# Will this change to a Trainium2 kernel pass its check?

The kernel runs 3 model parts in a row (wan, longf, mobilellm) on the 8 cores of one Trainium2 chip. It is written with Tile and Bass and kept as a source tree under src/, which a build step joins into one file. The check builds it, runs it in the instruction-level simulator with the race detector on, and compares the outputs with a reference. The source before the change passes.

## The change

~~~diff
--- a/src/common/consts.py
+++ b/src/common/consts.py
@@ -20,7 +20,7 @@
         table[even + 1, 1, even] = -1.0
         table[even, 1, even + 1] = 1.0
         self.stage = arena["tables"]
-        fetch(ctx, nc.scalar, "tables", [(self.stage[:], nc.inline_tensor(table, name="pair_tables")[:, :, :])], [self.stage])
+        fetch(ctx, nc.sync, "tables", [(self.stage[:], nc.inline_tensor(table, name="pair_tables")[:, :, :])], [self.stage])
         self.ident, self.turn, self.ones = arena["ident"], arena["turn"], arena["ones"]
         nc.gpsimd.memset(self.ones[:], 1.0)
         self.nc, self.values, self.known = nc, arena["values"], {}
--- a/src/common/order.py
+++ b/src/common/order.py
@@ -5,19 +5,22 @@
 def chain(*stages):
     for s in stages:
         yield from s
-def weave(main, other, lag=0, rate=1.0):
-    owed, step = 0.0, 0
-    for _ in main:
-        step += 1
-        if step > lag:
-            owed += rate
-        while owed >= 1.0 and next(other, other) is not other:
-            owed -= 1.0
+def first(n, stage):
+    for _ in range(n):
+        next(stage, None)
         yield
-    yield from other
-def once(work, *args):
-    work(*args)
-    yield
+def along(main, *lanes):
+    owed = [0.0] * len(lanes)
+    for step, _ in enumerate(main):
+        for n, (stage, first, rate) in enumerate(lanes):
+            if step >= first:
+                owed[n] += rate
+            while owed[n] >= 1.0:
+                owed[n] -= 1.0
+                next(stage, None)
+        yield
+    for stage, _, _ in lanes:
+        yield from stage
 def pipeline(n, *steps):
     for i in range(n + max(skew for skew, _ in steps)):
         for skew, work in steps:
--- a/src/common/stream.py
+++ b/src/common/stream.py
@@ -1,7 +1,7 @@
 from src.common.arena import Buf
 from src.common.types import BF16
 SLOT = 4608
-SLOTS = 10
+SLOTS = 9
 def ring_buf(stages):
     return Buf("ring", (128, SLOT), BF16, stages[0], stages[-1], copies=SLOTS)
 class Load:
--- a/src/schedule.py
+++ b/src/schedule.py
@@ -34,17 +34,17 @@
         drain(wan_output.rows(ctx))
         y0 = wan_output.send(ctx, holds[0])
         longf.run(ctx, handed[0])
-        ctx.net.land(y0, nc.sync)
-        ctx.net.retire("y0", nc.sync)
         longf_output.rows(ctx)
         h = mobilellm_handover.columns(ctx)
         mobilellm_handover.rows(ctx)
         y1 = longf_output.send(ctx, holds[1])
+        ctx.stream.ahead(99)
+        ctx.net.land(y0, nc.sync)
+        store(ctx, outs[0][:, :], holds[0][:, :])
+        ctx.net.land(y1, nc.sync)
+        store(ctx, outs[1][:, :], holds[1][:, :])
         mobilellm.run(ctx, h)
-        ctx.net.land(y1, nc.sync)
-    store(ctx, outs[0][:, :], holds[0][:, :])
-    store(ctx, outs[1][:, :], holds[1][:, :])
-    mobilellm.store_rows(ctx)
+        mobilellm.store_rows(ctx)
     for name in list(ctx.net.open):
         ctx.net.retire(name, nc.sync)
 
--- a/src/wan/attention.py
+++ b/src/wan/attention.py
@@ -5,26 +5,29 @@
 from src.common.vectors import wide
 from src.wan.config import HEADS, T
 S, TR, AV = (4, 6), (3,), (2,)
-def attend(ctx, t, keys, values, mix):
+def attend(ctx, keys, values, mix):
     nc, a, vec = ctx.nc, ctx.arena, ctx.vecs["wan"]
     q, rq, ps, p, pT, st, out = a["qT"], a["rq"], {}, {}, {}, {}, {}
-    def scores(i):
-        ps[i] = ctx.banks.take(S, (128, 1024), F32)
+    def scores(u):
+        t, i = divmod(u, HEADS)
+        ps[u] = ctx.banks.take(S, (128, 1024), F32)
         for b, k in enumerate(keys):
-            nc.tensor.matmul(ps[i][:, T * b:T * b + T], q[:, i, 128 * t:128 * t + 128], k[:, i, :], start=True, stop=True)
-    def weights(i):
-        p[i], st[i] = a.next("p"), a.next("st")
-        exponents(ctx, ps[i][:], p[i][:], st[i], rq[:, t:t + 1])
-    def turn(i):
-        divide(ctx, p[i][:], st[i])
-        pT[i] = a.next("pT")
-        flip(ctx, TR, p[i][:], [(128 * b, 128) for b in range(8)], pT[i][:], nc.vector.tensor_copy if i % 3 == 2 else nc.scalar.copy)
-    def sums(i):
+            nc.tensor.matmul(ps[u][:, T * b:T * b + T], q[:, i, 128 * t:128 * t + 128], k[:, i, :], start=True, stop=True)
+    def weights(u):
+        t = u // HEADS
+        p[u], st[u] = a.next("p"), a.next("st")
+        exponents(ctx, ps[u][:], p[u][:], st[u], rq[:, t:t + 1])
+    def turn(u):
+        divide(ctx, p[u][:], st[u])
+        pT[u] = a.next("pT")
+        flip(ctx, TR, p[u][:], [(128 * b, 128) for b in range(8)], pT[u][:], nc.vector.tensor_copy if u % 3 == 2 else nc.scalar.copy)
+    def sums(u):
+        t, i = divmod(u, HEADS)
         g, j = divmod(i, 4)
         if j == 0:
             out[g] = ctx.banks.take(AV, (128, 4, 128), F32)
-        accumulate(nc, out[g][:, j, :], [(v[:, 128 * i:128 * i + 128], pT[i][:, b, :]) for b, v in enumerate(values)])
+        accumulate(nc, out[g][:, j, :], [(v[:, 128 * i:128 * i + 128], pT[u][:, b, :]) for b, v in enumerate(values)])
         if i in (3, 5):
-            nc.vector.tensor_add(mix[:, 4 * g:4 * g + j + 1, :], out[g][:, 0:j + 1, :], wide(vec.col("b_v", 4 * g, j + 1), 128))
-    yield from pipeline(HEADS, (0, scores), (1, weights), (2, turn), (3, sums))
+            nc.vector.tensor_add(mix[t][:, 4 * g:4 * g + j + 1, :], out[g][:, 0:j + 1, :], wide(vec.col("b_v", 4 * g, j + 1), 128))
+    yield from pipeline(2 * HEADS, (0, scores), (1, weights), (2, turn), (3, sums))
 
--- a/src/wan/cross.py
+++ b/src/wan/cross.py
@@ -18,12 +18,12 @@
             w = ctx.stream.get(f"w_cq.{i // 3}", shape=(12, 384))
             at = 128 * (i % 3)
             accumulate(nc, ps[:, j, :], [(w[:, k, at:at + 128], xb[:, k, :]) for k in range(KT)])
-            if j % 2:
+            if j == 1 and g == 0:
                 yield
         rows = slice(4 * g, 4 * g + n)
         nc.vector.tensor_add(cq[:, rows, :], ps[:], wide(vec.col("b_cq", 4 * g, n), 128))
         nc.scalar.activation(sq[:, rows, :], cq[:, rows, :], ACT.Square)
-    yield
+        yield
     ctx.sums[t] = row_sums(ctx, ACC, f"cq{t}", sq, stat, stat_in, [slice(0, 128)])
     yield
 def attend(ctx, t, cq, stat, stat_in, rc, mix):
--- a/src/wan/layer.py
+++ b/src/wan/layer.py
@@ -1,16 +1,14 @@
-from src.common.order import chain, drain, weave
+from src.common.order import along, chain, drain, first
 from src.wan import attention, cross, ffn, ln1, mod, output, proj, reduce, start
 from src.wan.config import HEADS, T
 from src.wan.proj import TURN
 def begin(ctx, fetch_more):
     a = ctx.arena
+    start.inputs(ctx)
     ctx.stream.ahead(3)
-    start.inputs(ctx)
-    ctx.stream.ahead(2)
     start.vectors(ctx)
-    ctx.stream.ahead(4)
+    ctx.stream.ahead(6)
     start.memory_rows(ctx)
-    ctx.stream.ahead(1)
     fetch_more()
     ctx.consts.cast()
     mod.condition(ctx)
@@ -62,19 +60,22 @@
     ctx.q_sums = proj.row_sums(ctx, TURN, "q", sq, a["qstat"], a["qstat_in"], [slice(0, 128), slice(128, 256)])
     ctx.arrivals += ctx.net.forward(ctx.v_sent)
     yield
-def source(ctx):
+def source_keys(ctx):
     a, vec = ctx.arena, ctx.vecs["wan"]
     yield from start.memory(ctx)
     sq, pairs = a.next("sq"), []
     yield from proj.heads(ctx, "w_ck", lambda k: a["memT"][:, k, :], lambda i: a["gg"][:, i:i + 1], lambda i: a["bg"][:, 12 + i:13 + i],
                           lambda i: vec.col("b_ck", i), sq, lambda j, xg: pairs.append(xg))
     t = proj.post_key_sums(ctx, "mstat", sq, "mstat", "mstat_in")
-    yield from proj.values(ctx, "w_cv", lambda t, k: a["memT"][:, k, 128 * t:128 * t + 128], a["cv"])
+    yield
     rk = a.next("rk")
     proj.key_scale(ctx, "mstat", t, "mstat", "mstat_in", rk)
     for j in range(3):
         cross.source_keys(ctx, pairs[j], rk, j)
     yield
+def source_values(ctx):
+    a = ctx.arena
+    yield from proj.values(ctx, "w_cv", lambda t, k: a["memT"][:, k, 128 * t:128 * t + 128], a["cv"])
 def before_attention(ctx, res):
     proj.query_scale(ctx, "q", ctx.q_sums, ctx.arena["qstat"], ctx.arena["qstat_in"], ctx.arena["rq"])
     yield
@@ -88,29 +89,27 @@
     k = keys(ctx)
     for _ in range(HEADS + 2):
         next(k)
-    drain(weave(values(ctx), k, lag=0), queries(ctx))
-    drain(weave(source(ctx), chain(before_attention(ctx, res), prepare), lag=2))
+    drain(along(values(ctx), (k, 0, 1)), queries(ctx))
+    ck, cv = source_keys(ctx), source_values(ctx)
+    drain(along(ck, (before_attention(ctx, res), 2, 1), (prepare, 3, 1)))
     for t in ctx.arrivals:
         net.land(t, nc.tensor)
     k_tiles = [a["k_own"], *ctx.k_in]
     v_rows = [v[:, t, :] for v in (a["v_own"], *ctx.v_in) for t in range(2)]
     mix, xb, cq, stat, stat_in, rc = ([a.next(n) for _ in range(2)] for n in ("mixT", "xb", "cqT", "cstat", "cstat_in", "rc"))
-    drain(attention.attend(ctx, 0, k_tiles, v_rows, mix[0]))
-    drain(weave(attention.attend(ctx, 1, k_tiles, v_rows, mix[1]),
-                chain(reduce.attention_out(ctx, 0, "w_o", mix[0], res[0], xb[0], 2, "in_o"),
-                      cross.queries(ctx, 0, xb[0], cq[0], stat[0], stat_in[0]), reduce.add_bias(ctx, res[0], 2)), rate=1.7))
+    out = [reduce.attention_out(ctx, t, "w_o", mix[t], res[t], xb[t], 2, "in_o") for t in range(2)]
+    query = [cross.queries(ctx, t, xb[t], cq[t], stat[t], stat_in[t]) for t in range(2)]
+    drain(along(attention.attend(ctx, k_tiles, v_rows, mix), (first(2, cv), 2, 0.5), (out[0], 9, 1), (cv, 12, 1)))
     for name in ("k_near", "k_far", "k_hop", "v_near", "v_far", "v_hop"):
-        net.retire(name, nc.vector)
-    mix[0] = a.next("mixT")
-    drain(weave(cross.attend(ctx, 0, cq[0], stat[0], stat_in[0], rc[0], mix[0]),
-                reduce.attention_out(ctx, 1, "w_o", mix[1], res[1], xb[1], 2, "in_o")))
-    xb2 = [a.next("xb") for _ in range(2)]
-    drain(weave(reduce.attention_out(ctx, 0, "w_co", mix[0], res[0], xb2[0], None, "in_co"),
-                chain(cross.queries(ctx, 1, xb[1], cq[1], stat[1], stat_in[1]), reduce.add_bias(ctx, res[1], 2)), lag=2))
-    mix[1] = a.next("mixT")
-    drain(weave(cross.attend(ctx, 1, cq[1], stat[1], stat_in[1], rc[1], mix[1]), ffn.norm(ctx, 0, res[0], xb2[0])))
-    drain(weave(reduce.attention_out(ctx, 1, "w_co", mix[1], res[1], xb2[1], None, "in_co"), ffn.up(ctx, range(0, 9), 0), lag=2, rate=1.5))
-    drain(weave(ffn.norm(ctx, 1, res[1], xb2[1]), reduce.add_bias(ctx, res[0], 1)), ffn.up(ctx, range(0, 9), 1),
+        net.retire(name, nc.sync)
+    mix2, xb2 = [a.next("mixT") for _ in range(2)], [a.next("xb") for _ in range(2)]
+    seek = [cross.attend(ctx, t, cq[t], stat[t], stat_in[t], rc[t], mix2[t]) for t in range(2)]
+    out2 = [reduce.attention_out(ctx, t, "w_co", mix2[t], res[t], xb2[t], None, "in_co") for t in range(2)]
+    drain(query[0], along(seek[0], (chain(reduce.add_bias(ctx, res[0], 2), out[1]), 0, 1)))
+    drain(along(out2[0], (chain(query[1], reduce.add_bias(ctx, res[1], 2)), 2, 1)))
+    drain(along(seek[1], (ffn.norm(ctx, 0, res[0], xb2[0]), 0, 1)))
+    drain(along(out2[1], (ffn.up(ctx, range(0, 9), 0), 2, 1.5)))
+    drain(along(ffn.norm(ctx, 1, res[1], xb2[1]), (reduce.add_bias(ctx, res[0], 1), 0, 1)), ffn.up(ctx, range(0, 9), 1),
           reduce.add_bias(ctx, res[1], 1), ffn.up(ctx, range(9, 18)))
     drain(ffn.down(ctx, res, half_done))
 
--- a/src/wan/ln1.py
+++ b/src/wan/ln1.py
@@ -9,7 +9,7 @@
     x, n, mv, nT = a["x_rows"], a["n_rows"], a["mv"], a["nT"]
     row_stats(ctx, mv[:, t, :], a["bn"][:, t], x[:, t, :], EPS)
     nc.vector.tensor_scalar(n[:, t, :], x[:, t, :], mv[:, t, 0:1], mv[:, t, 1:2], op0=ALU.subtract, op1=ALU.mult)
-    rows_to_cols(ctx, RING, n[:, t], KT, lambda k0, m, ps: nc.scalar.copy(nT[:, t, k0:k0 + m, :], ps[:, :, :]), 6)
+    rows_to_cols(ctx, RING, n[:, t], KT, lambda k0, m, ps: nc.vector.tensor_copy(nT[:, t, k0:k0 + m, :], ps[:, :, :]), 6)
 def residual(ctx, t, res):
     nc = ctx.nc
     rows_to_cols(ctx, RING, ctx.arena["x_rows"][:, t], KT, lambda k0, m, ps: nc.scalar.copy(res[:, k0:k0 + m, :], ps[:, :, :]), 6)
--- a/src/wan/plan.py
+++ b/src/wan/plan.py
@@ -15,7 +15,7 @@
         Buf("x_rows", (128, 2, 1536), BF16, s, "w_mod"), Buf("n_rows", (128, 2, 1536), BF16, s, "w_mod"),
         Buf("bn", (128, 2, 3, 6), F32, s, s), Buf("mv", (128, 2, 2), F32, s, s),
         Buf("nT", (128, 2, KT, 128), BF16, s, "w_mod"),
-        Buf("mem_rows", (128, 2, 1536), BF16, s, "w_mem"), Buf("memT", (128, KT, MEM), BF16, "w_kv", "w_mem"),
+        Buf("mem_rows", (128, 2, 1536), BF16, s, "w_mem"), Buf("memT", (128, KT, MEM), BF16, "w_mem", "w_att"),
         Buf("xres", (128, KT, 128), F32, s, "w_down", copies=2),
         Buf("hT", (128, 2, KT, 128), BF16, "w_mod", "w_q"),
         Buf("cs_rows", (128, 2, 2, 64), BF16, s, "w_mod"), Buf("cs_twice", (128, 2, 2, 128), BF16, s, "w_mod"),
@@ -48,7 +48,7 @@
         Buf("h2T", (128, 2, KT, 128), BF16, "w_ln2", "w_up"),
         Buf("hid", (128, UP_TILES, T), BF16, "w_up", "w_down"),
         Buf("x3T", (128, KT, T), BF16, "w_down", "w_out"), Buf("x3b", (128, 8, 6, 32), BF16, "w_down", "l_qkv"),
-        Buf("y_rows", (128, 2, 1536), BF16, "w_out", "l_out"),
+        Buf("y_rows", (128, 2, 1536), BF16, "w_out", "m_out"),
     ]
 def loads(ins):
     out = []
--- a/src/wan/proj.py
+++ b/src/wan/proj.py
@@ -25,7 +25,7 @@
     nc, a = ctx.nc, ctx.arena
     cos, sin = (a[n][:].unsqueeze(1).broadcast_to([128, 2, T]) for n in ("cosT", "sinT"))
     t1, t2 = a.next("t1"), a.next("t1")
-    nc.gpsimd.tensor_mul(t1[:], xg[:], cos)
+    nc.vector.tensor_mul(t1[:], xg[:], cos)
     ps = ctx.banks.take(TURN, (128, 2, T), F32)
     for j in range(2):
         nc.tensor.matmul(ps[:, j, :], ctx.consts.turn[:], xg[:, j, :], start=True, stop=True)
--- a/src/wan/start.py
+++ b/src/wan/start.py
@@ -5,15 +5,15 @@
 RING = (4, 5, 6, 7)
 def inputs(ctx):
     nc, a, ins = ctx.nc, ctx.arena, ctx.ins
-    fetch(ctx, nc.scalar, "cond", [(a["cond_rows"][:], ins["wan_cond"].rearrange("o (t p) -> (o t) p", p=128))], [a["cond_rows"]])
+    fetch(ctx, nc.sync, "cond", [(a["cond_rows"][:], ins["wan_cond"].rearrange("o (t p) -> (o t) p", p=128))], [a["cond_rows"]])
     x = a["x_rows"]
     fetch(ctx, nc.scalar, "x", [(x[:, t, :], ins["wan_x"][128 * t:128 * t + 128, :]) for t in range(2)], [x])
     ctx.vecs["b_mod"] = Vectors(ctx, "b_", [("b_mod", ins["wan_b_mod"])], nc.scalar)
 def vectors(ctx):
     names = ["b_q", "b_k", "b_ck", "g_qn", "g_kn", "g_ckn", "g_cqn", "b_cq", "b_v", "b_cv", "b_o", "b_co", "b_down", "b_up"]
-    ctx.vecs["wan"] = Vectors(ctx, "w_", [(n, ctx.ins["wan_" + n]) for n in names], ctx.nc.sync)
+    ctx.vecs["wan"] = Vectors(ctx, "w_", [(n, ctx.ins["wan_" + n]) for n in names], ctx.nc.scalar)
     a = ctx.arena
-    fetch(ctx, ctx.nc.sync, "cs", [(a["cs_rows"][:, i], ctx.ins[n].rearrange("(t p) e -> p t e", p=128)) for i, n in enumerate(("wan_cos", "wan_sin"))], [a["cs_rows"]])
+    fetch(ctx, ctx.nc.scalar, "cs", [(a["cs_rows"][:, i], ctx.ins[n].rearrange("(t p) e -> p t e", p=128)) for i, n in enumerate(("wan_cos", "wan_sin"))], [a["cs_rows"]])
 def products(ctx):
     nc, a, v = ctx.nc, ctx.arena, ctx.vecs["wan"]
     v.turn(RING)
~~~

## Review

The diff cuts SLOTS from 10 to 9 in src/common/stream.py and adds ctx.stream.ahead(99) in src/schedule.py. How do ahead and get take ring slots, and which engine issues the loads?

~~~text
$ cat -n src/common/stream.py | sed -n '1,60p'
1	from src.common.arena import Buf
2	from src.common.types import BF16
3	SLOT = 4608
4	SLOTS = 10
5	def ring_buf(stages):
6	    return Buf("ring", (128, SLOT), BF16, stages[0], stages[-1], copies=SLOTS)
7	class Load:
8	    def __init__(self, name, *parts):
9	        self.name, self.parts = name, parts
10	    def issue(self, tc, slot, sem):
11	        with tc.tile_critical(done={(sem, 16 * len(self.parts)): [slot]}):
12	            for where, cols, src in self.parts:
13	                dst = view(slot, *where)
14	                tc.nc.sync.dma_start(out=dst if cols is None else dst[:, :, cols], in_=src).then_inc(sem, 16)
15	class Stream:
16	    def __init__(self, tc, arena, loads):
17	        self.tc, self.arena, self.loads = tc, arena, list(loads)
18	        self.issued, self.slots = 0, {}
19	        self.sems = [tc.alloc_semaphore(f"ring{i}") for i in range(SLOTS)]
20	    def ahead(self, n=1):
21	        for _ in range(min(n, len(self.loads) - self.issued)):
22	            load, slot = self.loads[self.issued], self.arena.next("ring")
23	            load.issue(self.tc, slot, self.sems[self.issued % SLOTS])
24	            self.issued += 1
25	            self.slots[load.name] = slot
26	    def get(self, name, off=0, parts=128, shape=None):
27	        while name not in self.slots:
28	            self.ahead()
29	        return view(self.slots[name], off, parts, shape)
30	def view(slot, off, parts, shape):
31	    n = 1
32	    for d in shape:
33	        n *= d
34	    assert off + n <= SLOT, (off, shape)
35	    flat = slot[0:parts, off:off + n]
36	    return flat if len(shape) == 1 else flat.rearrange("p (a b) -> p a b", a=shape[0])
37	def tall(src, cols):
38	    return src.rearrange("(k p) n -> p k n", p=128)[:, :, cols]
~~~

Stream.ahead takes arena.next("ring") per load and queues its DMA on nc.sync, line 14, capped by the remaining loads, line 21. With SLOTS at 9, ahead(99) is safe only for few remaining loads. From the src/schedule.py hunk: where do the load list and the store order stand?

~~~text
$ cat -n src/schedule.py | sed -n '1,60p'
1	from src.common import consts
2	from src.common.arena import Arena, Banks
3	from src.common.context import Ctx
4	from src.common.exchange import Net
5	from src.common.order import chain, drain
6	from src.common.rank0 import store
7	from src.common.stream import Stream, ring_buf
8	from src.common.types import BF16
9	from src.longf import handover as longf_handover
10	from src.longf import layer as longf
11	from src.longf import output as longf_output
12	from src.longf import plan as longf_plan
13	from src.longf import start as longf_start
14	from src.mobilellm import handover as mobilellm_handover
15	from src.mobilellm import layer as mobilellm
16	from src.mobilellm import plan as mobilellm_plan
17	from src.mobilellm import start as mobilellm_start
18	from src.wan import layer as wan
19	from src.wan import output as wan_output
20	from src.wan import plan as wan_plan
21	def run(tc, ins, outs, sbuf, psum):
22	    nc = tc.nc
23	    stages = wan_plan.STAGES + longf_plan.STAGES + mobilellm_plan.STAGES
24	    arena = Arena(sbuf, [ring_buf(stages), *consts.bufs(stages), *wan_plan.bufs(), *longf_plan.bufs(stages[0]), *mobilellm_plan.bufs(stages[0])], stages)
25	    ctx = Ctx(nc, tc, ins, outs, arena, Banks(psum))
26	    ctx.net, ctx.rank = Net(tc), nc.partition_id()
27	    ctx.stream = Stream(tc, arena, wan_plan.loads(ins) + longf_plan.loads(ins) + mobilellm_plan.loads(ins))
28	    holds = [nc.dram_tensor(f"y{i}_hold", shape, BF16) for i, shape in enumerate(([1024, 1536], [640, 768]))]
29	    with tc.manual_schedule():
30	        ctx.consts = consts.Consts(ctx)
31	        handed = []
32	        wan.run(ctx, lambda: (longf_start.fetches(ctx), mobilellm_start.fetches(ctx)),
33	                chain(longf.prepare(ctx), mobilellm.prepare(ctx)), lambda: handed.append(longf_handover.send(ctx)))
34	        drain(wan_output.rows(ctx))
35	        y0 = wan_output.send(ctx, holds[0])
36	        longf.run(ctx, handed[0])
37	        ctx.net.land(y0, nc.sync)
38	        ctx.net.retire("y0", nc.sync)
39	        longf_output.rows(ctx)
40	        h = mobilellm_handover.columns(ctx)
41	        mobilellm_handover.rows(ctx)
42	        y1 = longf_output.send(ctx, holds[1])
43	        mobilellm.run(ctx, h)
44	        ctx.net.land(y1, nc.sync)
45	    store(ctx, outs[0][:, :], holds[0][:, :])
46	    store(ctx, outs[1][:, :], holds[1][:, :])
47	    mobilellm.store_rows(ctx)
48	    for name in list(ctx.net.open):
49	        ctx.net.retire(name, nc.sync)
~~~

Line 27 joins wan, longf and mobilellm loads into one list; the new ahead(99) comes after y1 is sent and before mobilellm.run, so the remaining loads are likely mobilellm's. From mobilellm_plan.loads at line 27: how many loads does that plan hold and in which order?

~~~text
$ cat -n src/mobilellm/plan.py | sed -n '1,60p'
1	from src.common.arena import Buf
2	from src.common.stream import Load, tall
3	from src.common.types import BF16, F32
4	from src.mobilellm.config import D, FF_TILES, HEADS, KEYS, KT, KV_WIDTH, SEEN, T
5	STAGES = ["m_in", "m_qkv", "m_att", "m_o", "m_norm", "m_ff", "m_down", "m_out"]
6	def bufs(start):
7	    return [
8	        Buf("m_vrows", (18, 128), BF16, start, "w_mem"), Buf("m_vcols", (128, 18), F32, start, "m_norm"),
9	        Buf("m_edge", (128, 3), F32, start, "w_mem"), Buf("m_mask", (128, KEYS), BF16, start, "m_att"),
10	        Buf("m_cs", (128, 2, 32), BF16, start, "m_qkv"),
11	        Buf("l_yb", (128, 5, 6, 32), BF16, "l_out", "m_att"),
12	        Buf("m_in", (128, 4, 6, 32), BF16, "w_kv", "m_in"), Buf("m_rows", (128, SEEN), BF16, "w_kv", "m_o"),
13	        Buf("m_sq", (128, 4, 6, 32), BF16, "m_in", "m_in"), Buf("m_rstd", (128, T), F32, "m_in", "m_in"),
14	        Buf("m_u", (128, 6, T), BF16, "m_in", "m_in"), Buf("m_hT", (128, KT, T), BF16, "m_in", "m_ff"),
15	        Buf("m_t1", (128, 12, 64), F32, "m_qkv", "m_qkv"), Buf("m_t2", (128, 12, 64), F32, "m_qkv", "m_qkv"),
16	        Buf("m_qk", (128, 12, 64), BF16, "m_qkv", "m_qkv"),
17	        Buf("m_q", (128, HEADS, T), BF16, start, "m_att"),
18	        Buf("m_kv", (128, KV_WIDTH), BF16, start, "m_att"), Buf("m_kv_in", (128, KV_WIDTH), BF16, "w_kv", "m_att", copies=3),
19	        Buf("m_p", (128, KEYS), BF16, "m_att", "m_att", copies=3), Buf("m_pT", (128, 4, 3, T), BF16, "m_att", "m_att", copies=2),
20	        Buf("m_st", (128, 4), F32, "m_att", "m_att", copies=6),
21	        Buf("m_mix", (128, 5, T), BF16, "m_att", "m_o"),
22	        Buf("m_part", (128, 1, 384), BF16, "m_o", "m_down", copies=3),
23	        Buf("m_in_o", (128, 1, 384), BF16, "l_down", "m_o", copies=3), Buf("m_in_d", (128, 1, 384), BF16, "m_o", "m_down", copies=3),
24	        Buf("m_x1", (128, D), F32, "m_o", "m_out"), Buf("m_n", (128, D), BF16, "m_norm", "m_norm"),
25	        Buf("m_ss", (128, 2), F32, "m_norm", "m_norm"),
26	        Buf("m_gate", (128, 4, T), BF16, "m_ff", "m_ff", copies=2), Buf("m_hid", (128, FF_TILES, T), BF16, "m_ff", "m_down"),
27	        Buf("m_y", (128, D), BF16, "m_out", "m_out"), Buf("m_hold", (128, 4, D), BF16, "m_att", "m_out"),
28	    ]
29	def loads(ins):
30	    w = {n: ins["mobilellm_w_" + n] for n in ("q", "k", "v", "o", "gate", "up", "down")}
31	    b = (0, 128, (9, 448))
32	    out = [
33	        Load("m_q", ((0, 128, (9, 512)), None, tall(w["q"], slice(0, 512)))),
34	        Load("m_qkv", (b, slice(0, 64), tall(w["q"], slice(512, 576))), (b, slice(64, 256), tall(w["k"], slice(0, 192))),
35	             (b, slice(256, 448), tall(w["v"], slice(0, 192)))),
36	        Load("m_o", ((0, 128, (4, D)), None, tall(w["o"][0:512, :], slice(0, D)))),
37	        Load("m_o_last", ((0, 64, (D,)), None, w["o"][512:576, :])),
38	    ]
39	    for c in range(3):
40	        for n in ("gate", "up"):
41	            out.append(Load(f"m_{n}.{c}", ((0, 128, (9, 512)), None, tall(w[n], slice(512 * c, 512 * c + 512)))))
42	    for c in range(3):
43	        out.append(Load(f"m_down.{c}", ((0, 128, (12, 384)), None, tall(w["down"], slice(384 * c, 384 * c + 384)))))
44	    return out
~~~

mobilellm_plan.loads holds 4 loads at lines 33 to 37, 6 from lines 39 to 41 and 3 from lines 42 to 43, 13 against 9 slots, so ahead(99) could retake m_q's slot before its reader. From stream.ahead and stream.get: where in src are they called, and which loads are read in mobilellm?

~~~text
$ grep -rnE 'stream\.(ahead|get)\(|stream\.slots|def next|def __getitem__' src
src/wan/proj.py:9:        w = ctx.stream.get(f"{weight}.{i // 3}", shape=(12, 384))
src/wan/proj.py:62:        w = ctx.stream.get(f"{weight}.{c}", shape=(12, 384))
src/wan/reduce.py:13:            w, at = ctx.stream.get(f"{weight}.{m // 6}", shape=(6, 768)), 128 * (m % 6)
src/wan/cross.py:18:            w = ctx.stream.get(f"w_cq.{i // 3}", shape=(12, 384))
src/wan/layer.py:7:    ctx.stream.ahead(3)
src/wan/layer.py:9:    ctx.stream.ahead(2)
src/wan/layer.py:11:    ctx.stream.ahead(4)
src/wan/layer.py:13:    ctx.stream.ahead(1)
src/wan/mod.py:16:        w = ctx.stream.get(f"w_mod.{c}", shape=(12, 384))
src/wan/ffn.py:36:        w = ctx.stream.get(f"w_up.{m // 3}", shape=(12, n))
src/wan/ffn.py:52:        w, last = ctx.stream.get(slot, shape=(17, 256)), ctx.stream.get(slot, 17 * 256, 64, (256,))
src/mobilellm/sublayer.py:13:    w, last = ctx.stream.get("m_o", shape=(4, D)), ctx.stream.get("m_o_last", 0, 64, (D,))
src/mobilellm/sublayer.py:48:            w = ctx.stream.get(f"m_{n}.{c}", shape=(9, 512))
src/mobilellm/sublayer.py:57:        w = ctx.stream.get(f"m_down.{c}", shape=(12, 384))
src/mobilellm/qkv.py:18:    wa, wb = ctx.stream.get("m_q", shape=(9, 512)), ctx.stream.get("m_qkv", shape=(9, 448))
src/common/arena.py:44:    def __getitem__(self, name):
src/common/arena.py:48:    def next(self, name):
src/longf/sublayer.py:33:    w = ctx.stream.get("l_vo", 2304, shape=(3, 768))
src/longf/sublayer.py:40:        w, at = ctx.stream.get(f"l_up.{m // 6}", shape=(6, 768)), 128 * (m % 6)
src/longf/sublayer.py:45:        w, at = ctx.stream.get(f"l_down.{m // 3}", shape=(12, 384)), 128 * (m % 3)
src/longf/qkv.py:8:    wq, wk = (ctx.stream.get("l_qk", off, shape=(6, 384)) for off in (0, 2304))
src/longf/qkv.py:9:    wv = ctx.stream.get("l_vo", shape=(6, 384))
~~~

The grep shows ahead called in src/wan/layer.py at four lines; get at src/mobilellm/qkv.py:18 reads m_q and m_qkv, and src/mobilellm/sublayer.py:13 reads m_o. Is a ring slot retaken by arena.next at line 48 in any case?

~~~text
$ cat -n src/common/arena.py | sed -n '1,80p'
1	from dataclasses import dataclass
2	from concourse import bass, mybir
3	BANK = 2048
4	LIMIT = 212_800
5	@dataclass(frozen=True)
6	class Buf:
7	    name: str
8	    shape: tuple
9	    dtype: object
10	    first: str
11	    last: str
12	    copies: int = 1
13	    @property
14	    def slot_bytes(self):
15	        n = 1
16	        for d in self.shape[1:]:
17	            n *= d
18	        return -(-n * mybir.dt.size(self.dtype) // 32) * 32
19	    @property
20	    def bytes(self):
21	        return self.slot_bytes * self.copies
22	def place(bufs, stages):
23	    at = {s: i for i, s in enumerate(stages)}
24	    span = {b.name: (at[b.first], at[b.last]) for b in bufs}
25	    placed = {}
26	    for b in sorted(bufs, key=lambda b: -b.bytes * (1 + span[b.name][1] - span[b.name][0])):
27	        lo, hi = span[b.name]
28	        assert lo <= hi, b.name
29	        taken = sorted((placed[o.name], placed[o.name] + o.bytes) for o in bufs
30	                       if o.name in placed and span[o.name][0] <= hi and lo <= span[o.name][1])
31	        off = 0
32	        for a, z in taken:
33	            if off + b.bytes <= a:
34	                break
35	            off = max(off, z)
36	        assert off + b.bytes <= LIMIT, f"SBUF plan: no room for {b.name}"
37	        placed[b.name] = off
38	    return placed
39	class Arena:
40	    def __init__(self, pool, bufs, stages):
41	        self.pool, self.bufs = pool, {b.name: b for b in bufs}
42	        assert len(self.bufs) == len(bufs), "two buffers of one name"
43	        self.offsets, self.made, self.turn = place(bufs, stages), {}, {}
44	    def __getitem__(self, name):
45	        if name not in self.made:
46	            self.made[name] = self.next(name)
47	        return self.made[name]
48	    def next(self, name):
49	        b = self.bufs[name]
50	        turn = self.turn[name] = self.turn.get(name, -1) + 1
51	        off = self.offsets[name] + b.slot_bytes * (turn % b.copies)
52	        return self.pool.tile(list(b.shape), b.dtype, name=f"{name}_{turn}", offset=off)
53	class Banks:
54	    def __init__(self, pool):
55	        self.pool, self.turn, self.count = pool, {}, 0
56	    def take(self, ring, shape, dtype):
57	        turn = self.turn[ring] = self.turn.get(ring, -1) + 1
58	        self.count += 1
59	        bank = ring[turn % len(ring)]
60	        return self.pool.tile(list(shape), dtype, name=f"ps{self.count}", offset=bank * BANK)
~~~

The grep placed the mobilellm reads of ring loads in qkv.py:18 and sublayer.py:13, 48 and 57, behind mobilellm.run of the src/schedule.py hunk. In which order does mobilellm.run reach them, and does any of them run before ahead(99), for instance from prepare?

~~~text
$ cat -n src/mobilellm/layer.py | sed -n '1,60p'
1	from src.common.exchange import Send
2	from src.common.order import drain
3	from src.common.rank0 import store
4	from src.mobilellm import attention, qkv, start, sublayer
5	from src.mobilellm.config import D
6	RING = (0, 1, 2, 3, 4, 5, 6, 7)
7	def prepare(ctx):
8	    ctx.vecs["mobilellm"].turn((4, 5, 6, 7))
9	    start.mask(ctx)
10	    yield
11	    ctx.nc.gpsimd.memset(ctx.arena["m_q"][:], 0.0)
12	    ctx.nc.gpsimd.memset(ctx.arena["m_kv"][:], 0.0)
13	    yield
14	def output(ctx, y):
15	    hold = ctx.arena["m_hold"]
16	    def table(r):
17	        g, s = divmod(r, 2)
18	        cols = slice(576 * s, 576 * s + 576)
19	        return [Send(0, hold[:, g, cols], y[:, cols], 8)]
20	    ctx.net.land(ctx.net.post("y2", table, [hold], [y]), ctx.nc.sync)
21	def store_rows(ctx):
22	    store(ctx, ctx.outs[2].rearrange("(g p) d -> p g d", p=128), ctx.arena["m_hold"][:])
23	def run(ctx, h):
24	    sent = qkv.project(ctx, h, RING)
25	    kv_tiles = [ctx.arena["m_kv"], *(t.dsts[0] for t in sent[3:]), sent[2]]
26	    for t in ctx.net.forward(sent):
27	        ctx.net.land(t, ctx.nc.tensor)
28	    for name in ("m_in", "m_rows"):
29	        ctx.net.retire(name, ctx.nc.sync)
30	    drain(attention.attend(ctx, kv_tiles))
31	    mix = ctx.arena["m_mix"]
32	    for name in ("m_kv_near", "m_kv_far", "m_kv_hop"):
33	        ctx.net.retire(name, ctx.nc.sync)
34	    x1 = sublayer.attention_out(ctx, mix)
35	    output(ctx, sublayer.feed_forward(ctx, sublayer.norm(ctx, x1), x1))
~~~

Arena.next at lines 48 to 52 makes a new tile at offset turn modulo copies without asking about readers, mobilellm.run at line 24 starts qkv.project after ahead(99), and prepare, lines 7 to 13, reads no load. How does the library order a new tile over an old one whose reader comes later in program order?

~~~text
$ grep -rnE 'overlap|released|release\(|deadlock|manual_schedule|last_use|stale' lib/concourse/tile.py
(library or docs, not printed)
~~~

The grep pointed to lib/concourse/tile.py lines 78 and 93, where pairs of hazards and slot state are described, beside lines 596 and 2147 on overlaps. It did not show the ordering yet. What does the text around line 93 say about a tile whose slot is taken before its last reader?

~~~text
$ cat -n lib/concourse/tile.py | sed -n '70,130p'
(library or docs, not printed)
~~~

Lines 70 to 130 of lib/concourse/tile.py spoke of follow logging and of an error raised for unseeded slots; they did not settle a slot retaken before its reader. From pool.tile with an offset in src/common/arena.py:52: what does docs/ say of overlapping tiles, old readers and the manual order?

~~~text
$ grep -rnE 'offset|overlap|manual_schedule|releas|still (live|read)|deadlock' docs
(library or docs, not printed)
~~~

The lines gave no rule for tiles placed by offset. Does the library text say what an access to an older tile does once a newer one holds its bytes?

~~~text
$ grep -rnE '(older|newer|earlier|later|previous|next|replaced) tile|after (its|the) (slot|bytes|tile)|same bytes|shares? bytes|tiles? (at|with|on) .{0,30}offset|use.after|dead tile' lib/concourse
(library or docs, not printed)
~~~

Those lines named no rule for the older reader, so the slot semantics stay open for now. With nine slots m_down.1 and m_down.2 retake m_o and m_o_last, so sync may halt until attention_out reads. From src/schedule.py:4 and the net calls in mobilellm.run: which engine posts, lands and retires, and do sends wait on sync?

~~~text
$ cat -n src/common/exchange.py | sed -n '1,80p'
1	from dataclasses import dataclass, field
2	from concourse.replica_groups import get_cc_xor_peer_info
3	N_ARMS = 128
4	RANKS = 8
5	GROUPS = (2, 4, 6)
6	@dataclass
7	class Send:
8	    to: int
9	    out: object
10	    src: object
11	    engines: int = 16
12	    def count(self, rank):
13	        return min(self.engines, 16 if (self.to ^ rank) < 4 else 8)
14	@dataclass
15	class Line:
16	    recv: object
17	    sent: object
18	    arrived: int = 0
19	    left: int = 0
20	@dataclass
21	class Transfer:
22	    line: Line
23	    arrive: int
24	    leave: int
25	    dsts: list
26	    srcs: list
27	def _mask(full, n):
28	    bits = [b for b in range(16) if full >> b & 1][:n]
29	    return sum(1 << b for b in bits)
30	class Net:
31	    def __init__(self, tc):
32	        self.tc, self.nc, self.open, self.shared = tc, tc.nc, {}, {}
33	        self.lines, self.turn, self.pairs = 0, 0, [[], []]
34	    def _peer(self, arm, rank, to, n):
35	        p = get_cc_xor_peer_info(arm.logical, rank ^ to, node_id_4=arm.node_id_4)
36	        return dict(pid=p.peer_pid, routing_id=p.peer_routing_id, dma_engine_mask=_mask(p.peer_dma_mask, n))
37	    def _local(self, name):
38	        if name not in self.shared:
39	            self.shared[name] = self.tc.alloc_semaphore("net_" + name)
40	        return self.shared[name]
41	    def line(self, name):
42	        self.lines += 1
43	        return Line(*(self.tc.alloc_semaphore(f"{name}{self.lines}_{end}", fresh=True) for end in ("recv", "sent")))
44	    def post(self, name, table, dsts, srcs, after=None, line=None):
45	        nc = self.nc
46	        sends = {r: table(r) for r in range(RANKS)}
47	        arrive = {r: sum(s.count(q) for q in sends for s in sends[q] if s.to == r) for r in range(RANKS)}
48	        leave = {r: sum(s.count(r) for s in sends[r]) for r in range(RANKS)}
49	        line = line or self.line(name)
50	        all_in, all_out = max(arrive.values()), max(leave.values())
51	        line.arrived, line.left = line.arrived + all_in, line.left + all_out
52	        t = Transfer(line, line.arrived, line.left, dsts, srcs)
53	        posted = self._local("posted")
54	        with self.tc.tile_critical(done={(posted, 1): srcs + dsts}):
55	            if after is not None:
56	                nc.gpsimd.wait_ge(after.line.recv, after.arrive)
57	            for arm in nc.gpsimd.switch_core_id(n=N_ARMS):
58	                r = arm.logical % RANKS
59	                for s in sends[r]:
60	                    nc.gpsimd.remote_dma(s.out, s.src, remote_sem=line.recv, local_sem=line.sent, **self._peer(arm, r, s.to, s.count(r)))
61	                for sem, short in ((line.recv, all_in - arrive[r]), (line.sent, all_out - leave[r])):
62	                    if short:
63	                        nc.gpsimd.sem_inc(sem, short)
64	            nc.gpsimd.nop().then_inc(posted, 1)
65	        self.open[name] = t
66	        return t
67	    def land(self, t, engine):
68	        here = self._local(f"here_{engine.engine.name}")
69	        with self.tc.tile_critical(done={(here, 1): t.dsts}):
70	            engine.wait_ge(t.line.recv, t.arrive)
71	            engine.clobber_nop([engine.lower_ap(d if _is_ap(d) else d[:]) for d in t.dsts])
72	            engine.nop().then_inc(here, 1)
73	        t.dsts = []
74	    def retire(self, name, engine):
75	        t = self.open.pop(name)
76	        gone = self._local(f"gone_{engine.engine.name}")
77	        with self.tc.tile_critical(done={(gone, 1): t.srcs}):
78	            engine.wait_ge(t.line.sent, t.leave)
79	            engine.clobber_nop([engine.lower_ap(s if _is_ap(s) else s[:]) for s in t.srcs])
80	            engine.nop().then_inc(gone, 1)
~~~

Net.post issues on gpsimd, lines 56 to 64, while land and retire wait on the engine passed in, so kv sends are not issued on sync. From src/mobilellm/sublayer.py:13, which reads m_o and m_o_last: does any wait on sync stand between the attention and the last read of those slots?

~~~text
$ cat -n src/mobilellm/sublayer.py | sed -n '1,62p'
1	from src.common.matmul import accumulate
2	from src.common.norms import rsqrt
3	from src.common.order import drain
4	from src.common.residual import share_and_add
5	from src.common.types import ACT, ALU, BF16, F32
6	from src.mobilellm.config import D, EPS, FF_TILES, KT, SEEN, T
7	RING = (0, 1, 2, 3)
8	def _finish(ctx):
9	    return lambda c, part, ps: ctx.nc.scalar.copy(part[:, 0, :], ps)
10	def attention_out(ctx, mix):
11	    nc, a = ctx.nc, ctx.arena
12	    rows, x1 = a["m_rows"], a["m_x1"]
13	    w, last = ctx.stream.get("m_o", shape=(4, D)), ctx.stream.get("m_o_last", 0, 64, (D,))
14	    def product(c):
15	        cols = slice(384 * c, 384 * c + 384)
16	        ps = ctx.banks.take(RING, (T, 384), F32)
17	        accumulate(nc, ps[:], [(mix[:, i, :], w[:, i, cols]) for i in range(4)] + [(mix[0:64, 4, :], last[:, cols])])
18	        return ps[:]
19	    def ahead(c, part):
20	        at = 384 * (c % 2)
21	        nc.vector.tensor_add(x1[:, 384 * c:384 * c + 384], rows[:, at:at + 384], part[:, 0, :])
22	    def add(c, got):
23	        out = x1[:, 384 * c:384 * c + 384]
24	        nc.vector.tensor_add(out, out, got[:, 0, :])
25	    drain(share_and_add(ctx, "m_o", "m_part", "m_in_o", 3, product, _finish(ctx), ahead, add))
26	    return x1
27	def norm(ctx, x1):
28	    nc, a, vec = ctx.nc, ctx.arena, ctx.vecs["mobilellm"]
29	    n, ss, h = a["m_n"], a["m_ss"], a.next("m_hT")
30	    nc.scalar.activation(n[:], x1[:], ACT.Square, accum_out=ss[:, 0:1])
31	    rsqrt(ctx, ss[:, 1:2], ss[:, 0:1], D, EPS)
32	    nc.vector.tensor_scalar(n[:], x1[:], ss[:, 1:2], None, op0=ALU.mult)
33	    for k0, m in ((0, 5), (5, 4)):
34	        ps = ctx.banks.take((4, 5), (128, m, T), BF16)
35	        for j in range(m):
36	            k = k0 + j
37	            nc.tensor.transpose(ps[:, j, :], n[:, 128 * k:128 * k + 128], ctx.consts.ident[:])
38	        for j in range(m):
39	            k = k0 + j
40	            nc.vector.tensor_scalar(h[:, k, :], ps[:, j, :], vec.col("g_m", k), None, op0=ALU.mult)
41	    return h
42	def feed_forward(ctx, h, x1):
43	    nc, a = ctx.nc, ctx.arena
44	    hid, y = a["m_hid"], a["m_y"]
45	    for c in range(3):
46	        both = []
47	        for n in ("gate", "up"):
48	            w = ctx.stream.get(f"m_{n}.{c}", shape=(9, 512))
49	            ps = ctx.banks.take((0, 1, 2, 3, 4, 5, 6, 7), (128, 4, T), F32)
50	            for j in range(4):
51	                accumulate(nc, ps[:, j, :], [(w[:, k, 128 * j:128 * j + 128], h[:, k, :]) for k in range(KT)])
52	            both.append(ps)
53	        gate = a.next("m_gate")
54	        nc.scalar.activation(gate[:], both[0][:], ACT.Silu)
55	        nc.vector.tensor_mul(hid[:, 4 * c:4 * c + 4, :], gate[:], both[1][:])
56	    def product(c):
57	        w = ctx.stream.get(f"m_down.{c}", shape=(12, 384))
58	        ps = ctx.banks.take(RING, (T, 384), F32)
59	        accumulate(nc, ps[:], [(hid[:, i, :], w[:, i, :]) for i in range(FF_TILES)])
60	        return ps[:]
61	    def ahead(c, part):
62	        cols = slice(384 * c, 384 * c + 384)
~~~

src/mobilellm/sublayer.py line 17 reads m_o and m_o_last on the matmuls, and lines 10 to 26 show no sync wait before them; share_and_add was not read. The library's rule for an older tile's later reader stays open, as do the wan reorder and SBUF placement. Does the changed kernel halt on its ring slots?

## Verdict

1. The change cuts SLOTS from 10 to 9 and calls ahead(99) before mobilellm.run. Before, get issued mobilellm loads only on demand (stream.py:26-28), just before their readers. 2. Plan lines 33-43 list 4 + 6 + 3 = 13 loads. Likely 13 remain, four more than the slots. 3. Counting from zero, loads 9 to 12 (m_up.2, m_down.0, m_down.1, m_down.2) take the slots of m_q, m_qkv, m_o and m_o_last through arena.py:50-52. Their readers, qkv.py:18 and sublayer.py:13-17, are emitted afterwards. 4. Those DMAs are on sync (stream.py:14). Behind them in program order stand the y0 and y1 lands, then the retires at layer.py:29 and 33. Posts are on gpsimd and the kv land on tensor, so kv sends do not queue on sync. 5. The heaviest risk is that each new slot waits for the old tile's release while its readers come later, or wait on sync's retires through reused bytes. No line read showed Tile's rule or those placements, so this is open and weighed as a likely deadlock; the other outcomes are a stale read or a harmless stall. 6. Begin issues 3 + 6 = 9 loads, which fits the slots. Also open: wan's load order against get, memT and y_rows placement, and PSUM rings under along.

Forecast: deadlock.

## The check

~~~text
tile_stack_wan_longf_mobilellm.py: 50 modules, 1667 lines
E   concourse.bass_interp.DeadlockException: Deadlock detected!
E   Tile ring_48_17500 (needed by I-21985, InstRemoteWaitInc from src/common/stream.py:11) is waiting for a slot of tag 'offset=27648 bytes=9216 bufs=1 align_bytes=32' of pool 'arena' (bufs=1); all of that tag's slots are held by ring_39_17455.
E   If the tiles on a line above must be live at the same time, raise bufs= for their tag or give some of them another tag.
E   If tiles on the same bytes must be live at the same time, give one of them other bytes, for example with offset= or a larger ring window.
Core 0 deadlocked waiting for tile slot ring_48_17500 (space=SB, bytes=1179648, tag=Some("offset=27648 bytes=9216 bufs=1 align_bytes=32_arena_95")) in I-21985
(cores stuck: [0]; every core's waits and its program are in check.log)
1 failed
~~~

## Finding the cause

The check answered with a deadlock of the build: ring_48 in I-21985 waits for the bytes that ring_39 holds, nine turns earlier. From those two names: which instructions does check.log list as waiting?

~~~text
$ grep -rnE 'ring_39|ring_48|waiting|I-21985' check.log
2:Core 0, ins I-21986, InstNoOp from src/common/stream.py:11 deadlocked waiting for instruction I-21985, InstRemoteWaitInc from src/common/stream.py:11 to start in instruction I-21986
3:Core 0, ins I-17502, BassTileCriticalSection from src/common/stream.py:11 deadlocked waiting for instruction I-21985, InstRemoteWaitInc from src/common/stream.py:11 to start in instruction I-17502
4:Core 0, ins I-17502, BassTileCriticalSection from src/common/stream.py:11 deadlocked waiting for instruction I-21986, InstNoOp from src/common/stream.py:11 to start in instruction I-17502
5:Core 0, ins I-17504, InstRemoteWaitInc from src/common/stream.py:11 deadlocked waiting for instruction I-21985, InstRemoteWaitInc from src/common/stream.py:11 to complete in instruction I-17504
6:Core 0, ins I-17504, InstRemoteWaitInc from src/common/stream.py:11 deadlocked waiting for instruction I-17502, BassTileCriticalSection from src/common/stream.py:11 to start in instruction I-17504
7:Core 0, ins I-21987, InstNoOp from src/common/stream.py:11 deadlocked waiting for instruction I-17504, InstRemoteWaitInc from src/common/stream.py:11 to start in instruction I-21987
8:Core 0, ins I-21987, InstNoOp from src/common/stream.py:11 deadlocked waiting for instruction I-17502, BassTileCriticalSection from src/common/stream.py:11 to start in instruction I-21987
9:Core 0, ins I-21988, InstRemoteWaitInc from src/common/stream.py:11 deadlocked waiting for instruction I-17504, InstRemoteWaitInc from src/common/stream.py:11 to complete in instruction I-21988
10:Core 0, ins I-21988, InstRemoteWaitInc from src/common/stream.py:11 deadlocked waiting for instruction I-21987, InstNoOp from src/common/stream.py:11 to start in instruction I-21988
11:Core 0, ins I-21990, InstRemoteWaitInc from src/common/stream.py:11 deadlocked waiting for instruction I-21988, InstRemoteWaitInc from src/common/stream.py:11 to start in instruction I-21990
12:Core 0, ins I-21991, InstNoOp from src/common/stream.py:11 deadlocked waiting for instruction I-21990, InstRemoteWaitInc from src/common/stream.py:11 to start in instruction I-21991
13:Core 0, ins I-21991, InstNoOp from src/common/stream.py:11 deadlocked waiting for instruction I-21987, InstNoOp from src/common/stream.py:11 to start in instruction I-21991
14:Core 0, ins I-17507, BassTileCriticalSection from src/common/stream.py:11 deadlocked waiting for instruction I-21990, InstRemoteWaitInc from src/common/stream.py:11 to start in instruction I-17507
15:Core 0, ins I-17507, BassTileCriticalSection from src/common/stream.py:11 deadlocked waiting for instruction I-21991, InstNoOp from src/common/stream.py:11 to start in instruction I-17507
16:Core 0, ins I-17509, InstRemoteWaitInc from src/common/stream.py:11 deadlocked waiting for instruction I-21990, InstRemoteWaitInc from src/common/stream.py:11 to complete in instruction I-17509
[cut]
~~~

Lines 2 to 41 show two stalled ring loads, I-17502 and I-17507, then the land at src/common/exchange.py:69 behind them, so ring_46 and ring_47 were not named as stalled. From the readers of m_o in src/mobilellm: what does the attention or attention_out wait for?

~~~text
$ grep -rnE 'from src/mobilellm/(attention|qkv|sublayer)\.py.* deadlocked waiting for.*(exchange|stream|rank0|slot)' check.log
1048:Core 0, ins I-19471, InstTensorTensor from src/mobilellm/sublayer.py:24 deadlocked waiting for instruction I-19470, InstRemoteWaitInc from src/common/exchange.py:69 to complete in instruction I-19471
1049:Core 0, ins I-19471, InstTensorTensor from src/mobilellm/sublayer.py:24 deadlocked waiting for instruction I-22084, InstRemoteWaitInc from src/common/exchange.py:69 to start in instruction I-19471
1086:Core 0, ins I-19484, InstTensorTensor from src/mobilellm/sublayer.py:24 deadlocked waiting for instruction I-19483, InstRemoteWaitInc from src/common/exchange.py:69 to complete in instruction I-19484
1088:Core 0, ins I-19484, InstTensorTensor from src/mobilellm/sublayer.py:24 deadlocked waiting for instruction I-22094, InstRemoteWaitInc from src/common/exchange.py:69 to start in instruction I-19484
1127:Core 0, ins I-19497, InstTensorTensor from src/mobilellm/sublayer.py:24 deadlocked waiting for instruction I-19496, InstRemoteWaitInc from src/common/exchange.py:69 to complete in instruction I-19497
1128:Core 0, ins I-19497, InstTensorTensor from src/mobilellm/sublayer.py:24 deadlocked waiting for instruction I-22104, InstRemoteWaitInc from src/common/exchange.py:69 to start in instruction I-19497
1154:Core 0, ins I-19507, InstActivation from src/mobilellm/sublayer.py:30 deadlocked waiting for instruction I-22076, InstRemoteWaitInc from src/common/exchange.py:54 to start in instruction I-19507
1155:Core 0, ins I-19507, InstActivation from src/mobilellm/sublayer.py:30 deadlocked waiting for instruction I-22012, InstRemoteWaitInc from src/common/exchange.py:54 to start in instruction I-19507
1156:Core 0, ins I-19507, InstActivation from src/mobilellm/sublayer.py:30 deadlocked waiting for instruction I-22064, InstRemoteWaitInc from src/common/exchange.py:54 to start in instruction I-19507
1157:Core 0, ins I-19507, InstActivation from src/mobilellm/sublayer.py:30 deadlocked waiting for instruction I-22070, InstRemoteWaitInc from src/common/exchange.py:54 to start in instruction I-19507
1165:Core 0, ins I-19510, InstTensorScalarPtr from src/mobilellm/sublayer.py:32 deadlocked waiting for instruction I-22109, InstRemoteWaitInc from src/common/exchange.py:77 to start in instruction I-19510
1585:Core 0, ins I-19609, InstTensorTensor from src/mobilellm/sublayer.py:55 deadlocked waiting for instruction I-22012, InstRemoteWaitInc from src/common/exchange.py:54 to start in instruction I-19609
1588:Core 0, ins I-19609, InstTensorTensor from src/mobilellm/sublayer.py:55 deadlocked waiting for instruction I-22018, InstRemoteWaitInc from src/common/exchange.py:54 to start in instruction I-19609
2491:Core 0, ins I-20607, InstTensorTensor from src/mobilellm/sublayer.py:66 deadlocked waiting for instruction I-20606, InstRemoteWaitInc from src/common/exchange.py:69 to complete in instruction I-20607
[cut]
~~~

The printed lines show adds at src/mobilellm/sublayer.py:24 stalled on lands at exchange.py:69 and line 30 on posts at exchange.py:54, not the first stall of attention. From the m_o products behind them: which mobilellm instructions, in log order, are the first stalled on tensor, and on what?

~~~text
$ grep -rnE '^Core 0, ins [^ ]+ [A-Za-z]+ from src/(mobilellm/(qkv|attention)|common/(matmul|softmax|norms|turn|residual|vectors|flip|rows))\.py.*to (start|complete)' check.log
162:Core 0, ins I-18433, InstMatmult from src/common/softmax.py:24 deadlocked waiting for instruction I-22036, InstRemoteWaitInc from src/common/exchange.py:69 to start in instruction I-18433
163:Core 0, ins I-18434, InstMatmult from src/common/softmax.py:24 deadlocked waiting for instruction I-18406, InstRemoteWaitInc from src/common/exchange.py:69 to complete in instruction I-18434
164:Core 0, ins I-18434, InstMatmult from src/common/softmax.py:24 deadlocked waiting for instruction I-18433, InstMatmult from src/common/softmax.py:24 to start in instruction I-18434
165:Core 0, ins I-18435, InstMatmult from src/common/softmax.py:24 deadlocked waiting for instruction I-18412, InstRemoteWaitInc from src/common/exchange.py:69 to complete in instruction I-18435
166:Core 0, ins I-18435, InstMatmult from src/common/softmax.py:24 deadlocked waiting for instruction I-18433, InstMatmult from src/common/softmax.py:24 to start in instruction I-18435
167:Core 0, ins I-18435, InstMatmult from src/common/softmax.py:24 deadlocked waiting for instruction I-18434, InstMatmult from src/common/softmax.py:24 to start in instruction I-18435
168:Core 0, ins I-18436, InstMatmult from src/common/softmax.py:24 deadlocked waiting for instruction I-18418, InstRemoteWaitInc from src/common/exchange.py:69 to complete in instruction I-18436
169:Core 0, ins I-18436, InstMatmult from src/common/softmax.py:24 deadlocked waiting for instruction I-18433, InstMatmult from src/common/softmax.py:24 to start in instruction I-18436
170:Core 0, ins I-18436, InstMatmult from src/common/softmax.py:24 deadlocked waiting for instruction I-18435, InstMatmult from src/common/softmax.py:24 to start in instruction I-18436
171:Core 0, ins I-18436, InstMatmult from src/common/softmax.py:24 deadlocked waiting for instruction I-18434, InstMatmult from src/common/softmax.py:24 to start in instruction I-18436
172:Core 0, ins I-18437, InstMatmult from src/common/softmax.py:25 deadlocked waiting for instruction I-18436, InstMatmult from src/common/softmax.py:24 to start in instruction I-18437
173:Core 0, ins I-18437, InstMatmult from src/common/softmax.py:25 deadlocked waiting for instruction I-18433, InstMatmult from src/common/softmax.py:24 to start in instruction I-18437
174:Core 0, ins I-18437, InstMatmult from src/common/softmax.py:25 deadlocked waiting for instruction I-18435, InstMatmult from src/common/softmax.py:24 to start in instruction I-18437
175:Core 0, ins I-18437, InstMatmult from src/common/softmax.py:25 deadlocked waiting for instruction I-18434, InstMatmult from src/common/softmax.py:24 to start in instruction I-18437
176:Core 0, ins I-18439, InstMatmult from src/common/softmax.py:24 deadlocked waiting for instruction I-18437, InstMatmult from src/common/softmax.py:25 to start in instruction I-18439
[cut]
~~~

The first stalled attention matmuls, I-18433 to I-18436, wait for lands at src/common/exchange.py:69, among them I-18406, I-18412 and I-18418. From the stalled instructions between log lines 41 and 162: what do those lands, or the kv posts before them, wait for?

~~~text
$ cat -n check.log | sed -n '42,110p'
42	Core 0, ins I-17538, InstRemoteWaitInc from src/common/exchange.py:69 deadlocked waiting for instruction I-17534, BassTileCriticalSection from src/common/exchange.py:69 to start in instruction I-17538
43	Core 0, ins I-17538, InstRemoteWaitInc from src/common/exchange.py:69 deadlocked waiting for instruction I-17515, InstRemoteWaitInc from src/common/exchange.py:69 to start in instruction I-17538
44	Core 0, ins I-22002, InstNoOp from src/common/exchange.py:69 deadlocked waiting for instruction I-17534, BassTileCriticalSection from src/common/exchange.py:69 to start in instruction I-22002
45	Core 0, ins I-22002, InstNoOp from src/common/exchange.py:69 deadlocked waiting for instruction I-17538, InstRemoteWaitInc from src/common/exchange.py:69 to start in instruction I-22002
46	Core 0, ins I-22003, InstRemoteWaitInc from src/common/exchange.py:69 deadlocked waiting for instruction I-17538, InstRemoteWaitInc from src/common/exchange.py:69 to complete in instruction I-22003
47	Core 0, ins I-22003, InstRemoteWaitInc from src/common/exchange.py:69 deadlocked waiting for instruction I-22002, InstNoOp from src/common/exchange.py:69 to start in instruction I-22003
48	Core 0, ins I-17539, BassTileSwitchBlock from src/common/rank0.py:5 deadlocked waiting for instruction I-17538, InstRemoteWaitInc from src/common/exchange.py:69 to complete in instruction I-17539
49	Core 0, ins I-17539, BassTileSwitchBlock from src/common/rank0.py:5 deadlocked waiting for instruction I-22000, InstRemoteWaitInc from src/common/exchange.py:69 to complete in instruction I-17539
50	Core 0, ins I-17539, BassTileSwitchBlock from src/common/rank0.py:5 deadlocked waiting for instruction I-22003, InstRemoteWaitInc from src/common/exchange.py:69 to start in instruction I-17539
51	Core 0, ins I-22007, InstNoOp from src/common/exchange.py:54 deadlocked waiting for instruction I-22002, InstNoOp from src/common/exchange.py:69 to start in instruction I-22007
52	Core 0, ins I-17615, BassTileCriticalSection from src/common/exchange.py:54 deadlocked waiting for instruction I-22007, InstNoOp from src/common/exchange.py:54 to start in instruction I-17615
53	Core 0, ins I-17875, InstRemoteWaitInc from src/common/exchange.py:54 deadlocked waiting for instruction I-17615, BassTileCriticalSection from src/common/exchange.py:54 to start in instruction I-17875
54	Core 0, ins I-22008, InstNoOp from src/common/exchange.py:54 deadlocked waiting for instruction I-17615, BassTileCriticalSection from src/common/exchange.py:54 to start in instruction I-22008
55	Core 0, ins I-22008, InstNoOp from src/common/exchange.py:54 deadlocked waiting for instruction I-17875, InstRemoteWaitInc from src/common/exchange.py:54 to start in instruction I-22008
56	Core 0, ins I-22009, InstRemoteWaitInc from src/common/exchange.py:54 deadlocked waiting for instruction I-17875, InstRemoteWaitInc from src/common/exchange.py:54 to complete in instruction I-22009
[cut]
~~~

Log lines 51 to 52 and 91 to 97 show the next post after the lands, I-17615, waits for I-22007 and that for I-22002 of the land behind the ring loads, and I-18406 waits in turn for posts. From src/mobilellm/qkv.py:18: do m_q and m_qkv have readers before the kv posts?

~~~text
$ cat -n src/mobilellm/qkv.py | sed -n '1,60p'
1	from src.common.matmul import accumulate
2	from src.common.types import ALU, BF16, F32
3	from src.mobilellm.config import HD, HEADS, KT, KV, RATIO, T
4	def _turn(ctx, ps, heads, at):
5	    nc, a = ctx.nc, ctx.arena
6	    cos, sin = (a["m_cs"][:, i, :].unsqueeze(1) for i in range(2))
7	    x = ps.rearrange("p (h e) -> p h e", e=HD)
8	    t1, t2, out = (a[n][:, at:at + heads, :] for n in ("m_t1", "m_t2", "m_qk"))
9	    half = lambda v, i: v[:, :, 32 * i:32 * i + 32]
10	    wide = lambda v: v.broadcast_to([T, heads, 32])
11	    for i in range(2):
12	        nc.vector.tensor_mul(half(t1, i), half(x, i), wide(cos))
13	        nc.vector.tensor_mul(half(t2, i), half(x, 1 - i), wide(sin))
14	    nc.vector.tensor_sub(half(out, 0), half(t1, 0), half(t2, 0))
15	    nc.gpsimd.tensor_add(half(out, 1), half(t1, 1), half(t2, 1))
16	def project(ctx, h, ring):
17	    nc, a = ctx.nc, ctx.arena
18	    wa, wb = ctx.stream.get("m_q", shape=(9, 512)), ctx.stream.get("m_qkv", shape=(9, 448))
19	    ps_b, ps_a = ctx.banks.take(ring, (T, 448), F32), ctx.banks.take(ring, (T, 512), F32)
20	    accumulate(nc, ps_a[:], [(h[:, k, :], wa[:, k, :]) for k in range(KT)])
21	    accumulate(nc, ps_b[:], [(h[:, k, :], wb[:, k, :]) for k in range(KT)])
22	    kv = a["m_kv"]
23	    nc.scalar.copy(kv[:, 2 * T:], ps_b[:, 256:448])
24	    _turn(ctx, ps_b[:, 0:256], 4, 8)
25	    _turn(ctx, ps_a[:], 8, 0)
26	    rows = a["m_qk"][:].rearrange("p h e -> p (h e)")
27	    ps = ctx.banks.take(ring, (128, 6, T), BF16)
28	    for j in (5, 4, 0, 1, 2, 3):
29	        nc.tensor.transpose(ps[:, j, :], rows[:, 128 * j:128 * j + 128], ctx.consts.ident[:])
30	    for i in range(KV):
31	        j, b = divmod(HEADS + i, 2)
32	        at = slice(64 * (i % 2), 64 * (i % 2) + 64)
33	        nc.vector.tensor_copy(kv[at, T * (i // 2):T * (i // 2) + T], ps[64 * b:64 * b + 64, j, :])
34	    for i in range(HEADS):
35	        j, b = divmod(i, 2)
36	        to = 64 * ((i // RATIO) % 2)
37	        copy = nc.scalar.copy if i % 2 else nc.vector.tensor_copy
38	        copy(a["m_q"][to:to + 64, i, :], ps[64 * b:64 * b + 64, j, :])
39	    return ctx.net.gather("m_kv", *(a.next("m_kv_in") for _ in range(3)), kv)
~~~

The matmuls on m_q and m_qkv at src/mobilellm/qkv.py lines 20 and 21 come before the gather at line 39, so their slots free without a kv post, whereas m_o's reader stands behind the kv lands. Does the kernel build and match once ahead stays within the nine slots?

The message names ring_48 waiting for bytes held by ring_39, nine turns apart. The log stalls two ring loads, I-17502 and I-17507, ahead of the y0 land; with 13 mobilellm loads at the end of the list they are m_down.1 and m_down.2, over m_o and m_o_last. ctx.stream.ahead(99) in src/schedule.py queues all 13 on sync before mobilellm.run. m_down.1 waits for m_o's readers at src/mobilellm/sublayer.py:17, which follow the attention. The attention matmuls wait for lands at exchange.py:69 (I-18406), those for posts at exchange.py:54, and the first post (I-22007, I-17615) for I-22002 of a land behind the blocked loads. The circle closes. Before, get issued each of these 13 on demand. ahead(99) set it off; a nine-slot ring takes nine.

~~~diff
--- a/src/schedule.py
+++ b/src/schedule.py
@@ -38,7 +38,7 @@
         h = mobilellm_handover.columns(ctx)
         mobilellm_handover.rows(ctx)
         y1 = longf_output.send(ctx, holds[1])
-        ctx.stream.ahead(99)
+        ctx.stream.ahead(9)
         ctx.net.land(y0, nc.sync)
         store(ctx, outs[0][:, :], holds[0][:, :])
         ctx.net.land(y1, nc.sync)
~~~

The build likely orders the program, since the nine early loads, m_q to m_gate.2, wait on tiles whose readers were emitted earlier, and the last four are issued on demand by get. The check likely passes; an unrelated fault hidden behind the build's stop, in the wan reorder or buffer spans, stays possible.

~~~text
tile_stack_wan_longf_mobilellm.py: 50 modules, 1667 lines
E   concourse.bass_interp.WorkerRaceCondition: Worker process crashed during simulation: 1 (exit code 1), 2 (exit code 1), 3 (exit code 1), 5 (exit code 1), 6 (exit code 1), 8 (exit code 1)
E   Worker 1 raised bass_rust.RaceCondition: Multi-core race on m_in_d_2_20318: prior op issued by core 0, current op issued by core 1 (detected on core 0)
E   WRITE(m_in_d_2_20318) without proper synchronization with prior op READ(m_kv_in_1_17592) that updates m_kv_hop31_sent to 16, but this WRITE only waited on m_kv_hop31_sent >= 0. The prior op reads the source of core 0's remote-DMA group 53: 1 of 1 directions arrived; core 2 semaphore 189: arrival value 16, this WRITE is ordered after 0 (semaphore values counted in increments since the start of the program). The prior op is SDMA packets on hostgen queue block 1 (after this core's REBASE #1) engines 0,1,2,3,4,5,6,7,8,9,10,11,12,13,14,15 (#44 on engine 0).
E   Prior Instruction I-18131 :  PL RemoteDMAHostgenTriggerAnt out=[dt.bfloat16@m_kv_in_2_17593_set:[[448, 128], [1, 448]]] in=[dt.bfloat16@m_kv_in_1_17592_set:[[448, 128], [1, 448]]] local_sem_update=SyncUpdate(sync_type='semaphore', id=190, ant_name='m_kv_hop31_sent', update_mode='sem-add-imm', update_value=16, update_reg=None) dma_engine_masks=[65535] alu_ops=[0] n_srcs=[1] n_dsts=[1] dst_core_ids=[6] dst_routing_ids=[0] dst_write_sems=[189] dst_write_sem_names=['m_kv_hop31_recv'] src_core_ids=[256] src_read_sems=[256] src_read_sem_names=['']  layer=timed_kernel
E   Current Instruction I-20352 :  PL RemoteDMAHostgenTriggerAnt out=[dt.bfloat16@m_in_d_2_20318_set:[[384, 128], [1, 384]]] in=[dt.bfloat16@m_part_5_20317_set:[[384, 128], [1, 384]]] local_sem_update=SyncUpdate(sync_type='semaphore', id=151, ant_name='pair13_sent', update_mode='sem-add-imm', update_value=16, update_reg=None) dma_engine_masks=[65535] alu_ops=[0] n_srcs=[1] n_dsts=[1] dst_core_ids=[4] dst_routing_ids=[0] dst_write_sems=[150] dst_write_sem_names=['pair13_recv'] src_core_ids=[256] src_read_sems=[256] src_read_sem_names=['']  layer=timed_kernel
E   Prior READ AP: PhysicalAccessPattern(ap=[[448, 128], [1, 448]], offset=0, dtype=dt.bfloat16, dynamic_ap_info=None, memref='m_kv_in_1_17592', memsetref='m_kv_in_1_17592_set', shape_register=None, bass_ap=None)
E   Current WRITE AP: PhysicalAccessPattern(ap=[[384, 128], [1, 384]], offset=0, dtype=dt.bfloat16, dynamic_ap_info=None, memref='m_in_d_2_20318', memsetref='m_in_d_2_20318_set', shape_register=None, bass_ap=None)
E   Shadow view of prior READ:1994
E   Shadow view of current WRITE:2161
E   Prior Instruction Traceback:
E     File "test_sim_stack_wan_longf_mobilellm.py", line 1161, in test_tile_stack_wan_longf_mobilellm
E       _rtest()
E     File "test_sim_stack_wan_longf_mobilellm.py", line 867, in test_tile_stack_wan_longf_mobilellm
E       _ret = tile_stack_wan_longf_mobilellm_kernel(tc, ins, outs)
E     File "src/main.py:11, in tile_stack_wan_longf_mobilellm_kernel
E       schedule__run(tc, ins, outs, sbuf, psum)
E     File "src/schedule.py:46, in schedule__run
E       mobilellm_layer__run(ctx, h)
E     File "src/mobilellm/layer.py:26, in mobilellm_layer__run
E       for t in ctx.net.forward(sent):
E     File "src/common/exchange.py:94, in forward
E       hop_t = self.post(name + "_hop", lambda r: [common_exchange__Send(r ^ 2, hop[:], far[:])], [hop], [far], after=far_t)
E     File "src/common/exchange.py:60, in post
E       nc.gpsimd.remote_dma(s.out, s.src, remote_sem=line.recv, local_sem=line.sent, **self._peer(arm, r, s.to, s.count(r)))
E   Current Instruction Traceback:
E     File "test_sim_stack_wan_longf_mobilellm.py", line 1161, in test_tile_stack_wan_longf_mobilellm
E       _rtest()
E     File "test_sim_stack_wan_longf_mobilellm.py", line 867, in test_tile_stack_wan_longf_mobilellm
E       _ret = tile_stack_wan_longf_mobilellm_kernel(tc, ins, outs)
E     File "src/main.py:11, in tile_stack_wan_longf_mobilellm_kernel
E       schedule__run(tc, ins, outs, sbuf, psum)
E     File "src/schedule.py:46, in schedule__run
E       mobilellm_layer__run(ctx, h)
E     File "src/mobilellm/layer.py:35, in mobilellm_layer__run
E       mobilellm_layer__output(ctx, mobilellm_sublayer__feed_forward(ctx, mobilellm_sublayer__norm(ctx, x1), x1))
E     File "src/mobilellm/sublayer.py:67, in mobilellm_sublayer__feed_forward
E       common_order__drain(common_residual__share_and_add(ctx, "m_down", "m_part", "m_in_d", 3, product, mobilellm_sublayer___finish(ctx), ahead, add))
E     File "src/common/order.py:3, in common_order__drain
E       for _ in s:
E     File "src/common/residual.py:12, in common_residual__share_and_add
...
E       return self.post(name, lambda r: [common_exchange__Send(r ^ 1, dst[:], src[:])], [dst], [src], line=line)
E     File "src/common/exchange.py:60, in post
E       nc.gpsimd.remote_dma(s.out, s.src, remote_sem=line.recv, local_sem=line.sent, **self._peer(arm, r, s.to, s.count(r)))
E   (The other workers' errors are in this exception's `raised`, and on stderr.)
1 failed
~~~

The build now orders the program, but a data race appears: core 1's m_in_d_2 write lands on core 0's bytes without being ordered after its m_kv hop's read of them. Six workers raised. From this message: which tiles do the other workers name?

~~~text
$ grep -rnE 'race on|without proper sync|File "src/(wan|longf|mobilellm)/layer.py|Multi-core' check.log
31:bass_rust.RaceCondition: Multi-core race on m_in_d_2_20318: prior op issued by core 0, current op issued by core 1 (detected on core 0)
99:bass_rust.RaceCondition: Multi-core race on m_in_d_2_20318: prior op issued by core 1, current op issued by core 0 (detected on core 1)
167:bass_rust.RaceCondition: Multi-core race on m_in_d_2_20318: prior op issued by core 4, current op issued by core 5 (detected on core 4)
235:bass_rust.RaceCondition: Multi-core race on m_in_d_2_20318: prior op issued by core 5, current op issued by core 4 (detected on core 5)
303:bass_rust.RaceCondition: Multi-core race on m_in_d_2_20318: prior op issued by core 2, current op issued by core 3 (detected on core 2)
371:bass_rust.RaceCondition: Multi-core race on m_in_d_2_20318: prior op issued by core 7, current op issued by core 6 (detected on core 7)
438:E   Worker 1 raised bass_rust.RaceCondition: Multi-core race on m_in_d_2_20318: prior op issued by core 0, current op issued by core 1 (detected on core 0)
439:E   WRITE(m_in_d_2_20318) without proper synchronization with prior op READ(m_kv_in_1_17592) that updates m_kv_hop31_sent to 16, but this WRITE only waited on m_kv_hop31_sent >= 0. The prior op reads the source of core 0's remote-DMA group 53: 1 of 1 directions arrived; core 2 semaphore 189: arrival value 16, this 
459:E     File "src/mobilellm/layer.py:26, in mobilellm_layer__run
476:E     File "src/mobilellm/layer.py:35, in mobilellm_layer__run
~~~

The six printed races all name m_in_d_2, within a pair of neighbouring cores; the one spelled out has m_kv_in_1, the m_kv hop's source, as the prior read. From src/common/residual.py:12 in the traceback: what does share_and_add post, land and retire for m_o and m_down, and on which engines?

~~~text
$ cat -n src/common/residual.py | sed -n '1,40p'
1	LAG = 3
2	def share_and_add(ctx, name, part_buf, recv_buf, chunks, product, finish, ahead, add):
3	    net, lines, sent = ctx.net, ctx.net.pair_lines(chunks), []
4	    def join(c):
5	        recv, t = sent[c]
6	        net.land(t, ctx.nc.vector)
7	        add(c, recv)
8	        net.retire(f"{name}.{c}", ctx.nc.vector)
9	    for c in range(chunks):
10	        part, recv = ctx.arena.next(part_buf), ctx.arena.next(recv_buf)
11	        finish(c, part, product(c))
12	        sent.append((recv, net.swap(f"{name}.{c}", recv, part, lines[c])))
13	        ahead(c, part)
14	        if c >= LAG:
15	            join(c - LAG)
16	        yield
17	    for c in range(max(0, chunks - LAG), chunks):
18	        join(c)
19	        yield
~~~

The retires of the m_kv transfers stand on nc.sync at src/mobilellm/layer.py:33, and m_o to m_gate.2, which used to follow them on sync, now precede them. From Net.retire: on which engines do the other callers in src retire and land transfers?

~~~text
$ grep -rnE '\.(retire|land)\(' src
src/wan/proj.py:42:    ctx.net.land(t, nc.vector)
src/wan/proj.py:44:    ctx.net.retire(name, nc.vector)
src/wan/proj.py:55:    ctx.net.land(t, nc.vector)
src/wan/proj.py:57:    ctx.net.retire(name, nc.vector)
src/wan/layer.py:24:    mod.land(ctx, t)
src/wan/layer.py:96:        net.land(t, nc.tensor)
src/wan/layer.py:104:        net.retire(name, nc.sync)
src/wan/mod.py:25:    ctx.net.land(t, nc.vector)
src/wan/mod.py:33:    ctx.net.retire("mod", nc.vector)
src/mobilellm/handover.py:13:    ctx.net.land(ctx.net.post("m_in", table, [dst], [blocks]), nc.scalar)
src/mobilellm/handover.py:37:    ctx.net.land(ctx.net.post("m_rows", table, [dst], [src]), ctx.nc.vector)
src/mobilellm/layer.py:20:    ctx.net.land(ctx.net.post("y2", table, [hold], [y]), ctx.nc.sync)
src/mobilellm/layer.py:27:        ctx.net.land(t, ctx.nc.tensor)
src/mobilellm/layer.py:29:        ctx.net.retire(name, ctx.nc.sync)
src/mobilellm/layer.py:33:        ctx.net.retire(name, ctx.nc.sync)
src/schedule.py:42:        ctx.net.land(y0, nc.sync)
src/schedule.py:44:        ctx.net.land(y1, nc.sync)
src/schedule.py:49:        ctx.net.retire(name, nc.sync)
src/common/residual.py:6:        net.land(t, ctx.nc.vector)
src/common/residual.py:8:        net.retire(f"{name}.{c}", ctx.nc.vector)
src/longf/handover.py:20:    ctx.net.land(sent, nc.vector)
src/longf/layer.py:14:    ctx.net.retire("l_in", ctx.nc.sync)
src/longf/layer.py:16:    ctx.net.retire("l_k", ctx.nc.sync)
src/longf/layer.py:17:    ctx.net.retire("l_v", ctx.nc.sync)
src/longf/qkv.py:30:        ctx.net.land(ctx.net.post(name, table, [dst], [own]), ctx.nc.vector)
~~~

share_and_add finishes each part by the scalar copy of src/mobilellm/sublayer.py:9 before net.swap, and the grep shows src/mobilellm/layer.py:33 retiring on sync while src/mobilellm/handover.py:13 lands on scalar. Does a retire of the m_kv transfers on scalar, ahead of those copies, order the neighbour's m_in_d write after the hop's read?

The race names core 1's m_in_d_2 write over core 0's m_kv_in_1, which core 0's hop send (src/common/exchange.py:94) reads, with no order between the two. The wait for that send is the retire on sync at src/mobilellm/layer.py:33. Before, get in attention_out issued m_o on sync behind that retire, so the m_o products, the scalar copy at src/mobilellm/sublayer.py:9 and the swap followed it, and the neighbour's m_in_d send followed the m_o arrival. The ahead call added to src/schedule.py before mobilellm.run issues m_o and m_o_last before the retire, and that order is gone. Retiring the three m_kv transfers on scalar places the wait before the copies which feed the swaps, without giving up the early loads.

~~~diff
--- a/src/mobilellm/layer.py
+++ b/src/mobilellm/layer.py
@@ -30,7 +30,7 @@
     drain(attention.attend(ctx, kv_tiles))
     mix = ctx.arena["m_mix"]
     for name in ("m_kv_near", "m_kv_far", "m_kv_hop"):
-        ctx.net.retire(name, ctx.nc.sync)
+        ctx.net.retire(name, ctx.nc.scalar)
     x1 = sublayer.attention_out(ctx, mix)
     output(ctx, sublayer.feed_forward(ctx, sublayer.norm(ctx, x1), x1))
 
~~~

The race between m_in_d_2 and the m_kv hop's source likely disappears, because each core's m_o swaps then follow its own m_kv retires on scalar. The check likely passes; a similar lost order behind the m_in and m_rows retires, still on sync, remains possible.

~~~text
tile_stack_wan_longf_mobilellm.py: 50 modules, 1667 lines
Relative error of output 0 in the simulator: 2.445e-03
Relative error of output 1 in the simulator: 4.971e-03
Relative error of output 2 in the simulator: 5.856e-03
1 passed
~~~

The fix was run again with one part left out at a time (lines of the changed kernel):
- src/mobilellm/layer.py:33: needed; without it: E   concourse.bass_interp.WorkerRaceCondition: Worker process crashed during simulation: 1 (exit code 1), 2 (exit code 1), 3 (exit code 1), 4 (exit code 1), 6 (exit code 1), 8 (exit code 1)
- src/schedule.py:41: needed; without it: E   concourse.bass_interp.DeadlockException: Deadlock detected!

## Why

ahead(99) in src/schedule.py queued all 13 mobilellm loads on sync before mobilellm.run. ring_48 (m_down.1) needed the bytes of ring_39 (m_o), whose readers follow the attention; the attention waited for lands (I-18406), these for posts, and post I-17615, through I-22007, for I-22002 of a land behind the stalled loads. The build deadlocked, and again without the ahead(9) edit.

The first try slipped in weighing only an unrelated fault: ahead(9) put m_o's load before the m_kv retires on sync, and m_in_d_2 raced with the hop's read. Retiring on scalar passed; leaving that out raced again, but no run isolates the lost order.

In these runs, m_down.1 queued before m_o's readers failed; issued after those readers were emitted it held, with the m_kv retires ahead of m_o's load on sync or of the part copies on scalar.

Read before the verdict: src/common/stream.py:1-60, src/schedule.py:1-60, src/mobilellm/plan.py:1-60, src/common/arena.py:1-80, src/mobilellm/layer.py:1-60, lib/concourse/tile.py:70-130, src/common/exchange.py:1-80, src/mobilellm/sublayer.py:1-62.
